# Will this change to a Trainium2 kernel pass its check?

The kernel runs 4 model parts in a row (lintf, samvit, mingru, tinystar) on the 8 cores of one Trainium2 chip. It is written with Tile and Bass and kept as a source tree under src/, which a build step joins into one file. The check builds it, runs it in the instruction-level simulator with the race detector on, and compares the outputs with a reference. The source before the change passes.

## The change

~~~diff
--- a/src/common/arena.py
+++ b/src/common/arena.py
@@ -7,7 +7,7 @@
     "w2": 61440,
     "w3": 11264,
     "w4": 27648,
-    "recv": 16704,
+    "recv": 13632,
     "act": 22528,
 }
 START = {}
--- a/src/common/exchange.py
+++ b/src/common/exchange.py
@@ -26,8 +26,8 @@
     if last:
         trigger.wait_op(last[-1].sem, last[-1].count, "sem-ge")
     return _track(p, arrived, trigger.ins.remote_sem_inc(), dst, sent, pool.remote_dma_broadcast_local_sem_inc, src, ready)
-def gather(p, name, every, mine, ready):
-    return _broadcast(p, name, every, mine, ready, repeat="R p f -> S p R f")
+def gather(p, name, every, mine, ready, pattern="R p f -> S p R f"):
+    return _broadcast(p, name, every, mine, ready, repeat=pattern)
 def scatter(p, name, out, mine, ready, pattern="R p S f -> S p R f", **sizes):
     return _broadcast(p, name, out, mine, ready, rearrange=pattern, sizes=sizes or None)
 def swap(p, *sends):
--- a/src/common/slots.py
+++ b/src/common/slots.py
@@ -1,7 +1,8 @@
 from src.common.arena import pack
 from src.common.isa import BF16
 PLAN = pack("recv", 0, ("l_attend", "t_sum"), [
-    ("l.states", (128, 8, 260), BF16),
+    ("l.shares", (128, 260), BF16),
+    ("l.state", (128, 4, 65), BF16),
     ("l.h2s", (128, 2, 512), BF16),
     ("l.qfar", (128, 2, 512), BF16),
     ("s.other", (128, 384), BF16),
--- a/src/lintf/attend.py
+++ b/src/lintf/attend.py
@@ -1,4 +1,5 @@
 from src.common.elu import elu1
+from src.common.isa import ALU, X
 from src.common.mm import bias_row, chain, rows_by
 from src.common.norm import centred, statistics
 from src.common.turn import bf16, scaled, turn
@@ -17,18 +18,17 @@
         src = bf16(p.bank[bank])
         for n in range(2):
             k = first + n
-            m = scaled(p, lane, t("l.hT")[:, k, :], src[:, n * 128 : n * 128 + 128],
-                       C.column(cols, C.NORM_A, k, C.GAIN), C.column(cols, C.NORM_A, k, C.BIAS), [turned, ready])
-        p.bank[bank].free = m
-        marks.append(m)
+            marks.append(scaled(p, lane, t("l.hT")[:, k, :], src[:, n * 128 : n * 128 + 128],
+                                C.column(cols, C.NORM_A, k, C.GAIN), C.column(cols, C.NORM_A, k, C.BIAS), [turned, ready]))
+        p.bank[bank].free = marks[-1]
     return marks
 def keys_values(p, hT):
     t, rows = p.t, p.t("l.rows")
     ones = p.pool.memset(t("l.v")[:, :, 64:65], 1.0)
     bias = lambda row: (*bias_row(p, rows, row, ALL, 128), p.stream.mark("l.row_k" if row == C.ROW_K else "l.rows"))
-    spin(p, 6, 2)
     kb, vb = p.bank[2], p.bank[3]
-    k = chain(p, kb.ap, rows_by(t("l.hT"), t("l.wk"), ALL) + [bias(C.ROW_K)], [hT, p.stream.mark("l.wk")])
+    steps = [(t("l.hT")[:, i, :], t("l.wk")[:, i, ALL], hT[i]) for i in (0, 2, 1, 3)]
+    k = chain(p, kb.ap, [bias(C.ROW_K)] + steps, [p.stream.mark("l.wk")])
     v = chain(p, vb.ap, rows_by(t("l.hT"), t("l.wv"), ALL) + [bias(C.ROW_V)], [p.stream.mark("l.wv")])
     spin(p, 6, 1)
     k = elu1(p, t("l.k"), kb, t("l.low"), t("l.exp"), k)
@@ -45,6 +45,7 @@
     bank.free = p.dve.after(m).tensor_copy(t("l.mine"), out)
     return bank.free
 def stage(p):
+    p.fold = p.dve.after(p.ident_ready).tensor_reduce(p.t("l.fold"), p.t("ident").rearrange("p (r q) -> p q r", r=8), X, ALU.max)
     spin(p, 6, 8, p.ident_ready)
     hT = norm(p)
     kv = keys_values(p, hT)
--- a/src/lintf/mix.py
+++ b/src/lintf/mix.py
@@ -1,3 +1,4 @@
+from src.common import exchange
 from src.common.elu import elu1
 from src.common.isa import ALU
 from src.common.mm import bias_col, bias_row, chain, cols_by, rows_by
@@ -7,25 +8,26 @@
 from src.lintf import config as C
 ALL = slice(0, 512)
 RESIDUAL = 7
-def queries(p, k):
+def queries(p):
     t, bank = p.t, p.bank[5]
     for j in range(4):
         s = slice(j * 128, j * 128 + 128)
         steps = cols_by(t("l.hT"), t("l.wq"), s) + [bias_col(p, t("l.rows"), C.ROW_Q, s, 128)]
         m = chain(p, bank.ap[:, s], steps, p.stream.mark("l.wq"))
-    return elu1(p, t("l.qT").rearrange("p j r -> p (j r)"), bank, t("l.low"), t("l.exp"), m, k)
+    return m
 def residual(p):
     t = p.t
     columns(p, t("l.cols")[:, C.NORM_M : C.BIAS_UP], [(t("l.wide_m"), FOUR)], 0, p.stream.mark("l.vec"), p.act)
     p.act.copy(t("l.cols")[:, C.BIAS_UP : C.BIAS_UP + 8], t("l.bup"))
     bias = bias_row(p, t("l.rows"), C.ROW_O, ALL, 128)
     return chain(p, p.bank[RESIDUAL].ap, [(t("ident"), t("l.x")), bias], [p.bank[RESIDUAL].free, p.stream.mark("l.rows2")], part="first")
-def summed(p, states):
+def summed(p, mine):
     t, bank = p.t, p.bank[6]
-    out = bank.ap[:, 0:260]
-    m = chain(p, out, [(t("ident"), t("l.states")[:, s, :]) for s in range(8)], [states.there, bank.free])
-    bank.free = p.act.after(m).copy(t("l.state").rearrange("p j f -> p (j f)"), out)
-    return bank.free
+    shares = exchange.scatter(p, "parts", t("l.shares"), t("l.mine").rearrange("p j f -> p (j f)"), mine, "R (S q) f -> S (R q) f", q=16)
+    q = queries(p)
+    m = p.pe.after(shares.there, p.fold, bank.free).matmul(bank.ap[0:16, 0:260], t("l.fold"), t("l.shares"), start=True, stop=True)
+    bank.free = p.dve.after(m).tensor_copy(t("l.sum"), bank.ap[0:16, 0:260])
+    return q, exchange.gather(p, "states", t("l.state").rearrange("p j f -> p (j f)"), t("l.sum"), bank.free, "R q f -> S (R q) f")
 def ratio(p, q, state):
     t, pair = p.t, p.pairs[0]
     for par in range(2):
@@ -47,13 +49,11 @@
     b = p.act.after(high).copy(t("l.mT")[:, 2:4, :], src(3))
     p.bank[2].free, p.bank[3].free = a, b
     return [a, b]
-def stage(p, k, states):
-    q = queries(p, k)
+def stage(p, k, q, states):
+    q = elu1(p, p.t("l.qT").rearrange("p j r -> p (j r)"), p.bank[5], p.t("l.low"), p.t("l.exp"), q, k)
     residual(p)
-    spin(p, 4, 5)
-    state = summed(p, states)
-    spin(p, 4, 1)
-    mT = ratio(p, q, state)
+    spin(p, 4, 4)
+    mT = ratio(p, q, states.there)
     spin(p, 4, 1)
     return chain(p, p.bank[RESIDUAL].ap, rows_by(p.t("l.mT"), p.t("l.wo"), ALL), [mT, p.stream.mark("l.wo")], part="next")
 
--- a/src/lintf/plan.py
+++ b/src/lintf/plan.py
@@ -8,6 +8,7 @@
         ("l.bup", (128, 8), BF16),
         ("l.cols", (128, 24), F32),
         ("l.rows", (5, 512), BF16),
+        ("l.fold", (128, 16), BF16),
     ]),
     *pack("w1", 0, (A, M), [
         ("l.wk", (128, 4, 512), BF16),
@@ -31,7 +32,7 @@
         ("l.k", (128, 512), BF16),
         ("l.v", (128, 8, 65), BF16),
         ("l.mine", (128, 4, 65), BF16),
-        ("l.state", (128, 4, 65), BF16),
+        ("l.sum", (16, 260), BF16),
         ("l.qT", (128, 4, 128), BF16),
         ("l.den", (128, 2, 4, 1), F32),
         ("l.mix", (128, 8, 64), BF16),
--- a/src/schedule.py
+++ b/src/schedule.py
@@ -49,12 +49,13 @@
             consts.make(p)
             nc.gpsimd.remote_dma_hostgen_rebase()
             k, mine = l_attend.stage(p)
-            states = exchange.gather(p, "states", t("l.states"), t("l.mine").rearrange("p j f -> p (j f)"), mine)
+            q, states = l_mix.summed(p, mine)
             s_attend.empty(p)
             p.stream.unpark("s.vec", "s.rows")
-            p.stream.through("s.wk", after=states.here)
-            parts = l_mlp.stage(p, l_mix.stage(p, k, states), lambda: s_attend.ahead(p), lambda: s_attend.prepare(p))
+            p.stream.through("s.wq", after=states.ready)
+            parts = l_mlp.stage(p, l_mix.stage(p, k, q, states), lambda: s_attend.ahead(p), lambda: s_attend.prepare(p))
             norm.roots(p)
+            p.dve.after(states.here)
             rows, ready = l_mlp.send(p, 0, side, parts[0])
             p.stream.through("s.down2", after=rows.ready)
             late = lambda: rest.extend(l_mlp.send(p, 1, side, parts[1]))
~~~

## Review

The diff changes the default-pattern call gather in src/common/exchange.py and adds a second broadcast named parts before the one named states. This read of the file asks which semaphores, counts and waits a broadcast takes, and what the fields here, there and ready of its result stand for.

~~~text
$ cat -n src/common/exchange.py | sed -n '1,70p'
1	from concourse.libnrt import CoreAddress, get_dma_mask_from_physical, logical_to_physical_core_id
2	from concourse.replica_groups import get_cc_xor_peer_info
3	from src.common.isa import GROUP
4	from src.common.lanes import Mark
5	CORES_PER_NODE = 128
6	TO_FIRST = 4 * 16 + 4 * 8
7	class Sent:
8	    def __init__(self, here, there, ready):
9	        self.here, self.there, self.ready = here, there, ready
10	def _semaphores(p, name):
11	    return [p.tc.alloc_semaphore(f"{name}_{end}", fresh=True) for end in ("in", "out")]
12	def _track(p, arrived, n, dst, sent, m, src, ready):
13	    p.foreign += [(arrived, n, dst), (sent, m, src)]
14	    return Sent(Mark(sent, m), Mark(arrived, n), flat(ready))
15	def flat(marks):
16	    if isinstance(marks, (list, tuple)):
17	        return [m for part in marks for m in flat(part)]
18	    return [] if marks is None else [marks]
19	def _broadcast(p, name, dst, src, ready, **how):
20	    arrived, sent = _semaphores(p, name)
21	    pool, last = p.nc.gpsimd, flat(ready)
22	    p.pool.after(last[:-1])
23	    if not p.entered:
24	        how["bir_kernel_barrier"], p.entered = GROUP, True
25	    trigger = pool.remote_dma_broadcast_einops(dst, src, remote_sem=arrived, local_sem=sent, **how)
26	    if last:
27	        trigger.wait_op(last[-1].sem, last[-1].count, "sem-ge")
28	    return _track(p, arrived, trigger.ins.remote_sem_inc(), dst, sent, pool.remote_dma_broadcast_local_sem_inc, src, ready)
29	def gather(p, name, every, mine, ready):
30	    return _broadcast(p, name, every, mine, ready, repeat="R p f -> S p R f")
31	def scatter(p, name, out, mine, ready, pattern="R p S f -> S p R f", **sizes):
32	    return _broadcast(p, name, out, mine, ready, rearrange=pattern, sizes=sizes or None)
33	def swap(p, *sends):
34	    ends = [_semaphores(p, name) for name, *_ in sends]
35	    pool = p.nc.gpsimd
36	    for arm in pool.switch_core_id(n=CORES_PER_NODE):
37	        peer = get_cc_xor_peer_info(arm.logical, 4)
38	        for (arrived, sent), (_, theirs, mine, ready) in zip(ends, sends):
39	            for m in flat(ready):
40	                pool.wait_ge(m.sem, m.count)
41	            pool.remote_dma(theirs, mine, remote_sem=arrived, local_sem=sent, pid=peer.peer_pid, routing_id=peer.peer_routing_id, dma_engine_mask=peer.peer_dma_mask)
42	    n = bin(peer.peer_dma_mask).count("1")
43	    return [_track(p, arrived, n, theirs, sent, n, mine, ready) for (arrived, sent), (_, theirs, mine, ready) in zip(ends, sends)]
44	def share(p, name, slots, mine, ready):
45	    ends = [_semaphores(p, f"{name}{k}") for k in range(2)]
46	    pool, sent = p.nc.gpsimd, ends[0][1]
47	    for arm in pool.switch_core_id(n=CORES_PER_NODE):
48	        peer, self_ = get_cc_xor_peer_info(arm.logical, 4), CoreAddress.from_physical(logical_to_physical_core_id(arm.logical))
49	        slot = 1 - arm.logical % 8 // 4
50	        for m in flat(ready):
51	            pool.wait_ge(m.sem, m.count)
52	        for pid, rid, mask in ((peer.peer_pid, peer.peer_routing_id, peer.peer_dma_mask), (self_.pnc, self_.rid, 0xFFFF & ~peer.peer_dma_mask)):
53	            pool.remote_dma(slots[slot], mine, remote_sem=ends[slot][0], local_sem=sent, pid=pid, routing_id=rid, dma_engine_mask=mask)
54	    n = bin(peer.peer_dma_mask).count("1")
55	    p.foreign += [(ends[k][0], n, slots[k]) for k in range(2)] + [(sent, 16, mine)]
56	    return [Mark(end[0], n) for end in ends], Mark(sent, 16)
57	def to_first(p, name, pieces, ready):
58	    arrived, sent = _semaphores(p, name)
59	    pool = p.nc.gpsimd
60	    for arm in pool.switch_core_id(n=CORES_PER_NODE):
61	        rank = arm.logical % 8
62	        here, there = (logical_to_physical_core_id(k) for k in (arm.logical, arm.logical - rank))
63	        first, mask = CoreAddress.from_physical(there), get_dma_mask_from_physical(here, there)
64	        for m in flat(ready):
65	            pool.wait_ge(m.sem, m.count)
66	        for gathered, mine in pieces:
67	            pool.remote_dma(gathered[rank], mine(rank), remote_sem=arrived, local_sem=sent, pid=first.pnc, routing_id=first.rid, dma_engine_mask=mask)
68	        own = len(pieces) * bin(mask).count("1")
69	        if rank:
70	            pool.nop().then_inc(arrived, len(pieces) * TO_FIRST)
~~~

The file shows two semaphores per broadcast: here waits for the local send (source read), there for arrival, ready for the source's producer. No line of the diff waits for here of the broadcast parts, which reads l.mine. From the plan hunk of the diff: where do l.mine, l.sum and l.fold lie, and until when do they live?

~~~text
$ cat -n src/lintf/plan.py | sed -n '1,60p'
1	from src.common.arena import pack
2	from src.common.isa import BF16, F32
3	A, M, SAMVIT = "l_attend", "l_mlp", "s_mlp"
4	PLAN = [
5	    *pack("const", 1024, (A, M), [
6	        ("l.wide_a", (2, 512), BF16),
7	        ("l.wide_m", (2, 512), BF16),
8	        ("l.bup", (128, 8), BF16),
9	        ("l.cols", (128, 24), F32),
10	        ("l.rows", (5, 512), BF16),
11	    ]),
12	    *pack("w1", 0, (A, M), [
13	        ("l.wk", (128, 4, 512), BF16),
14	        ("l.wv", (128, 4, 512), BF16),
15	        ("l.wq", (128, 4, 512), BF16),
16	        ("l.wo", (128, 4, 512), BF16),
17	        ("l.up", (128, 4, 1024), BF16),
18	        ("l.down", (128, 8, 512), BF16),
19	    ]),
20	    *pack("w1", 32768, (M, SAMVIT), [
21	        ("l.q", (128, 2, 512), BF16),
22	        ("l.y", (128, 2, 512), BF16),
23	    ]),
24	    *pack("w1", 36864, (A, M), [("l.x1z", (128, 2, 512), F32)]),
25	    *pack("act", 0, (A, M), [
26	        ("l.x", (128, 512), BF16),
27	        ("l.xn", (128, 512), BF16),
28	        ("l.hT", (128, 4, 128), BF16),
29	        ("l.low", (128, 512), F32),
30	        ("l.exp", (128, 512), F32),
31	        ("l.k", (128, 512), BF16),
32	        ("l.v", (128, 8, 65), BF16),
33	        ("l.mine", (128, 4, 65), BF16),
34	        ("l.state", (128, 4, 65), BF16),
35	        ("l.qT", (128, 4, 128), BF16),
36	        ("l.den", (128, 2, 4, 1), F32),
37	        ("l.mix", (128, 8, 64), BF16),
38	        ("l.mT", (128, 4, 128), BF16),
39	        ("l.h2T", (128, 4, 128), BF16),
40	        ("l.hid", (128, 2, 8, 128), BF16),
41	    ]),
42	]
~~~

The plan listing shows l.mine and l.state packed in act from offset 0, named for l_attend to l_mlp, and const from offset 1024; it does not show who takes those bytes next. This grep asks where every pack call over src/ places its tiles.

~~~text
$ grep -rnE 'pack\(' src
src/tinystar/plan.py:5:    *pack("const", 4608, ("s_attend", S), [
src/tinystar/plan.py:11:    *pack("const", 15616, (FIRST, S), [
src/tinystar/plan.py:17:    *pack("w4", 0, (FIRST, A), [
src/tinystar/plan.py:21:    *pack("w4", 18432, ("s_mlp", A), [("t.kT", (128, 12, 3, 128), BF16)]),
src/tinystar/plan.py:22:    *pack("w1", 36864, ("m_scan", A), [
src/tinystar/plan.py:27:    *pack("w2", 20480, ("m_scan", S), [
src/tinystar/plan.py:32:    *pack("act", 2048, (A, S), [
src/tinystar/plan.py:47:    *pack("act", 4096, (A, S), [
src/tinystar/plan.py:54:    *pack("w2", 0, (A, S), [
src/tinystar/plan.py:58:    *pack("w2", 9216, (M, S), [
src/samvit/plan.py:5:    *pack("const", 7360, (FIRST, M), [
src/samvit/plan.py:13:    *pack("w2", 0, (FIRST, M), [
src/samvit/plan.py:22:    *pack("w4", 18432, (FIRST, A), [("s.hank", (128, 6, 224), BF16)]),
src/samvit/plan.py:23:    *pack("act", 0, (A, M), [
src/samvit/plan.py:27:    *pack("act", 4096, (A, M), [
src/samvit/plan.py:36:    *pack("act", 11392, (A, A), [
src/samvit/plan.py:40:    *pack("act", 11392, (M, M), [
src/common/slots.py:3:PLAN = pack("recv", 0, ("l_attend", "t_sum"), [
src/common/slots.py:14:]) + pack("const", 5504, ("l_attend", "t_sum"), [("t.all", (96, 8, 96), BF16)])
src/common/arena.py:18:def pack(region, start, span, items):
src/common/consts.py:5:PLAN = pack("const", 0, (FIRST, LAST), [
src/mingru/plan.py:5:    *pack("const", 1024, ("s_attend", M), [
src/mingru/plan.py:13:    *pack("w3", 0, (FIRST, M), [
src/mingru/plan.py:19:    *pack("w1", 0, ("m_scan", M), [
src/mingru/plan.py:24:    *pack("act", 0, (A, T), [("m.y1", (64, 768), BF16)]),
src/mingru/plan.py:25:    *pack("act", 2048, (A, M), [
src/mingru/plan.py:32:    *pack("act", 5120, (A, M), [
src/mingru/plan.py:40:    *pack("act", 12288, (A, T), [
src/lintf/plan.py:5:    *pack("const", 1024, (A, M), [
src/lintf/plan.py:12:    *pack("w1", 0, (A, M), [
src/lintf/plan.py:20:    *pack("w1", 32768, (M, SAMVIT), [
src/lintf/plan.py:24:    *pack("w1", 36864, (A, M), [("l.x1z", (128, 2, 512), F32)]),
src/lintf/plan.py:25:    *pack("act", 0, (A, M), [
~~~

The grep lists the pack calls; the plan in src/samvit/plan.py packs act tiles from 0, 4096 and 11392, in the region that also holds l.mine. It did not show the arena's region bases, as those are no pack call. This read asks how src/common/arena.py turns spans and offsets into memory, what it asserts, and whether it orders successive tenants.

~~~text
$ cat -n src/common/arena.py | sed -n '1,60p'
1	from concourse import mybir
2	from src.common.isa import BF16, F32
3	STAGES = ("l_attend", "l_mlp", "s_attend", "s_mlp", "m_scan", "m_gates", "m_mlp", "t_attend", "t_mlp", "t_sum")
4	SIZES = {
5	    "const": 19968,
6	    "w1": 49152,
7	    "w2": 61440,
8	    "w3": 11264,
9	    "w4": 27648,
10	    "recv": 16704,
11	    "act": 22528,
12	}
13	START = {}
14	for _name, _size in SIZES.items():
15	    START[_name] = sum(SIZES[k] for k in START)
16	TOTAL = sum(SIZES.values())
17	WIDTH = {BF16: 2, F32: 4}
18	def pack(region, start, span, items):
19	    out, at = [], start
20	    for name, shape, dtype in items:
21	        free = WIDTH[dtype]
22	        for n in shape[1:]:
23	            free *= n
24	        out.append((name, START[region] + at, free, shape, dtype, (STAGES.index(span[0]), STAGES.index(span[1]))))
25	        at += (free + 31) // 32 * 32
26	    assert at <= SIZES[region], f"{region}: {at} bytes packed, {SIZES[region]} in the region"
27	    return out
28	def check(plan):
29	    assert len({p[0] for p in plan}) == len(plan), "two tensors of one name"
30	    for i, (a, at, n, _, _, span) in enumerate(plan):
31	        for b, bt, m, _, _, other in plan[:i]:
32	            if at < bt + m and bt < at + n and span[0] <= other[1] and other[0] <= span[1]:
33	                raise AssertionError(f"{a} and {b} share bytes in one stage")
34	class Arena:
35	    def __init__(self, tc, plan, stack):
36	        check(plan)
37	        nc = self.nc = tc.nc
38	        base = (nc.sbuf_base + 63) // 64 * 64
39	        pad = base - nc.sbuf_base
40	        stack.enter_context(nc.sbuf_tensor("arena", [128, TOTAL + pad], mybir.dt.uint8))
41	        self.plan = {p[0]: p for p in plan}
42	        self.base, self.placed = base, {}
43	        self.pairs = [stack.enter_context(nc.psum_tensor(f"pair{i}", [128, 2, 512], F32)) for i in range(4)]
44	    def ap(self, name):
45	        if name not in self.placed:
46	            _, at, _, shape, dtype, _ = self.plan[name]
47	            self.placed[name] = self.nc.alloc_sbuf_tensor_at(name, list(shape), dtype, offset=self.base + at)
48	        t = self.placed[name]
49	        return t[tuple(slice(None) for _ in shape_of(t))]
50	def shape_of(t):
51	    return t.shape
~~~

The grep of pack calls shows src/samvit/plan.py placing act tiles from 0 and from 4096, in the region where l.mine and l.sum of src/lintf/plan.py also lie. Which samvit tiles cover the bytes of l.mine and l.sum, and from which stage does each live?

~~~text
$ cat -n src/samvit/plan.py | sed -n '1,50p'
1	from src.common.arena import pack
2	from src.common.isa import BF16, F32
3	FIRST, A, M = "l_attend", "s_attend", "s_mlp"
4	PLAN = [
5	    *pack("const", 7360, (FIRST, M), [
6	        ("s.wide", (4, 768), BF16),
7	        ("s.tall", (6, 128), BF16),
8	        ("s.cols", (128, 66), F32),
9	        ("s.bup", (128, 12), BF16),
10	        ("s.rows", (3, 768), BF16),
11	        ("s.half", (3, 768), BF16),
12	    ]),
13	    *pack("w2", 0, (FIRST, M), [
14	        ("s.wq", (128, 6, 384), BF16),
15	        ("s.wk", (128, 6, 384), BF16),
16	        ("s.wv", (128, 6, 384), BF16),
17	        ("s.own", (128, 3, 768), BF16),
18	        ("s.far", (128, 3, 768), BF16),
19	        ("s.up", (128, 6, 1536), BF16),
20	        ("s.down", (128, 12, 768), BF16),
21	    ]),
22	    *pack("w4", 18432, (FIRST, A), [("s.hank", (128, 6, 224), BF16)]),
23	    *pack("act", 0, (A, M), [
24	        ("s.xn", (128, 768), BF16),
25	        ("s.mT", (128, 3, 128), BF16),
26	    ]),
27	    *pack("act", 4096, (A, M), [
28	        ("s.hT", (128, 6, 128), BF16),
29	        ("s.qT", (128, 3, 128), BF16),
30	        ("s.kT", (128, 3, 128), BF16),
31	        ("s.v", (128, 6, 64), BF16),
32	        ("s.top", (128, 2, 3), F32),
33	        ("s.pr", (128, 2, 3, 128), BF16),
34	        ("s.prT", (128, 2, 3, 128), BF16),
35	    ]),
36	    *pack("act", 11392, (A, A), [
37	        ("s.shifted", (128, 2, 3, 128), F32),
38	        ("s.inverse", (128, 3, 128), F32),
39	    ]),
40	    *pack("act", 11392, (M, M), [
41	        ("s.xh", (128, 768), F32),
42	        ("s.h2T", (128, 6, 128), BF16),
43	        ("s.hid", (128, 12, 128), BF16),
44	        ("s.part", (128, 768), BF16),
45	    ]),
46	]
~~~

Packed at 32-byte steps, l.mine is bytes 9248 to 9768 and l.sum 9792 to 10312 of act; s.pr begins at 7968 and s.prT at 9504, so both overlap. Nothing in the arena orders tenants. Who writes these tiles, and who waits on states?

~~~text
$ grep -rnE '"s\.prT?"|"s\.other"|states|"l\.(mine|state|low|exp|shares)"|foreign|"const", (1024|4608)|spin\(p, [0-9]+, [0-9]+, ' src
src/tinystar/plan.py:5:    *pack("const", 4608, ("s_attend", S), [
src/samvit/mlp.py:22:    other = t("s.other").rearrange("p (k r) -> p k r", k=3)
src/samvit/mlp.py:30:    spin(p, 4, 2, after=p.steps[0])
src/samvit/mlp.py:31:    spin(p, 4, 2, after=p.steps[1])
src/samvit/mlp.py:40:    spin(p, 4, 4, after=turned[1])
src/samvit/plan.py:33:        ("s.pr", (128, 2, 3, 128), BF16),
src/samvit/plan.py:34:        ("s.prT", (128, 2, 3, 128), BF16),
src/samvit/scores.py:18:    return p.act.after(m).activation(t("s.pr")[:, par, :, :], shifted, FN.Exp)
src/samvit/scores.py:24:        k = (lane if j == 2 else lane.quiet).transpose(dst[:, j, :], t("s.pr")[:, par, j, :], t("ident"))
src/samvit/scores.py:25:    bank.free = p.dve.after(k).tensor_copy(t("s.prT")[:, par, :, :], dst) if par == 0 else p.act.after(k).copy(t("s.prT")[:, par, :, :], dst)
src/samvit/scores.py:42:                m = (lane if last else lane.quiet).matmul(out[par * 64 : par * 64 + 64, j, :], a, t("s.prT")[:, par, j, :], start=True, stop=True)
src/samvit/attend.py:31:    spin(p, 2, 1, after=p.steps[0])
src/schedule.py:52:            states = exchange.gather(p, "states", t("l.states"), t("l.mine").rearrange("p j f -> p (j f)"), mine)
src/schedule.py:55:            p.stream.through("s.wk", after=states.here)
src/schedule.py:56:            parts = l_mlp.stage(p, l_mix.stage(p, k, states), lambda: s_attend.ahead(p), lambda: s_attend.prepare(p))
src/schedule.py:65:            (heads,) = exchange.swap(p, ("heads", t("s.other"), t("s.mT").rearrange("p j r -> p (j r)"), mT))
src/schedule.py:99:                p.foreign += [(m.sem, m.count, p.gathered[name]) for m in h2s.ready]
src/common/slots.py:4:    ("l.states", (128, 8, 260), BF16),
src/common/slots.py:7:    ("s.other", (128, 384), BF16),
src/common/exchange.py:13:    p.foreign += [(arrived, n, dst), (sent, m, src)]
src/common/exchange.py:55:    p.foreign += [(ends[k][0], n, slots[k]) for k in range(2)] + [(sent, 16, mine)]
src/common/exchange.py:74:        p.foreign += [(arrived, len(pieces) * TO_FIRST, gathered), (sent, len(pieces) * 16, mine(0))]
src/common/program.py:34:            self.foreign = []
src/common/program.py:37:            for sem, count, ap in self.foreign:
src/mingru/plan.py:5:    *pack("const", 1024, ("s_attend", M), [
src/lintf/mix.py:16:    return elu1(p, t("l.qT").rearrange("p j r -> p (j r)"), bank, t("l.low"), t("l.exp"), m, k)
src/lintf/mix.py:23:def summed(p, states):
src/lintf/mix.py:26:    m = chain(p, out, [(t("ident"), t("l.states")[:, s, :]) for s in range(8)], [states.there, bank.free])
src/lintf/mix.py:27:    bank.free = p.act.after(m).copy(t("l.state").rearrange("p j f -> p (j f)"), out)
src/lintf/mix.py:35:            m = (lane if j == 3 else lane.quiet).matmul(out[:, j, :], t("l.qT")[lo : lo + 64, j, :], t("l.state")[lo : lo + 64, j, :], start=True, stop=True)
src/lintf/mix.py:50:def stage(p, k, states):
src/lintf/mix.py:54:    state = summed(p, states)
src/lintf/mlp.py:18:    spin(p, 2, 2, after=p.steps[0])
src/lintf/mlp.py:19:    spin(p, 2, 2, after=p.steps[1])
src/lintf/plan.py:5:    *pack("const", 1024, (A, M), [
src/lintf/plan.py:29:        ("l.low", (128, 512), F32),
src/lintf/plan.py:30:        ("l.exp", (128, 512), F32),
src/lintf/plan.py:33:        ("l.mine", (128, 4, 65), BF16),
src/lintf/plan.py:34:        ("l.state", (128, 4, 65), BF16),
src/lintf/attend.py:34:    k = elu1(p, t("l.k"), kb, t("l.low"), t("l.exp"), k)
(42 lines in all)
~~~

The grep shows s.pr written by ACT (scores.py line 18) and half 1 of s.prT by ACT, half 0 by DVE (line 25). Half 1 begins at 10272, so l.sum's last 40 bytes lie under the ACT copy, while the diff puts the wait on DVE. What orders that ACT copy behind DVE?

~~~text
$ cat -n src/samvit/scores.py | sed -n '1,50p'
1	from src.common.isa import ALU, FN, X
2	from src.common.turn import bf16
3	from src.common.warm import spin
4	from src.samvit.attend import EVEN, ODD
5	MIX, SUMS = 7, 3
6	def scores(p, par, qk):
7	    t, lo, bank = p.t, par * 64, p.bank[(EVEN, ODD)[par]]
8	    for j in range(3):
9	        lane = p.pe.after(qk)
10	        m = (lane if j == 2 else lane.quiet).matmul(bank.ap[:, j * 128 : j * 128 + 128], t("s.qT")[lo : lo + 64, j, :], t("s.kT")[lo : lo + 64, j, :], start=False, stop=True, skip_group_check=True)
11	    return m
12	def weights(p, par, m):
13	    t, bank = p.t, p.bank[(EVEN, ODD)[par]]
14	    s = bank.ap[:, 0:384].rearrange("p (j r) -> p j r", j=3)
15	    top, shifted = t("s.top")[:, par, :], t("s.shifted")[:, par, :, :]
16	    m = p.dve.after(m).tensor_reduce(top, s, X, ALU.max)
17	    m = bank.free = p.dve.after(m).tensor_tensor(shifted, s, top.rearrange("p (j a) -> p j a", a=1).to_broadcast([128, 3, 128]), ALU.subtract)
18	    return p.act.after(m).activation(t("s.pr")[:, par, :, :], shifted, FN.Exp)
19	def turned(p, par, m):
20	    t, bank = p.t, p.bank[par]
21	    dst = bf16(bank)[:, 0:384].rearrange("p (j r) -> p j r", j=3)
22	    for j in range(3):
23	        lane = p.pe.after(m, bank.free)
24	        k = (lane if j == 2 else lane.quiet).transpose(dst[:, j, :], t("s.pr")[:, par, j, :], t("ident"))
25	    bank.free = p.dve.after(k).tensor_copy(t("s.prT")[:, par, :, :], dst) if par == 0 else p.act.after(k).copy(t("s.prT")[:, par, :, :], dst)
26	    return bank.free
27	def stage(p, qk, v):
28	    t = p.t
29	    raw = [scores(p, par, qk) for par in range(2)]
30	    spin(p, 4, 3)
31	    raised = [weights(p, par, raw[par]) for par in range(2)]
32	    ready = [turned(p, par, raised[par]) for par in range(2)]
33	    spin(p, 4, 1)
34	    ones, marks = t("ones").to_broadcast([128, 64]), []
35	    for name in (SUMS, MIX):
36	        out = p.bank[name].ap[:, 0:384].rearrange("p (j r) -> p j r", j=3)
37	        for par in range(2):
38	            for j in range(3):
39	                lane = p.pe.after(ready[par], v, p.bank[name].free)
40	                a = ones if name == SUMS else t("s.v")[:, 2 * j + par, :]
41	                last = par == 1 and j == 2
42	                m = (lane if last else lane.quiet).matmul(out[par * 64 : par * 64 + 64, j, :], a, t("s.prT")[:, par, j, :], start=True, stop=True)
43	        marks.append(m)
44	    inverse, view = t("s.inverse"), lambda b: p.bank[b].ap[:, 0:384].rearrange("p (j r) -> p j r", j=3)
45	    m = p.bank[SUMS].free = p.act.after(marks[0]).activation(inverse, view(SUMS), FN.Ln)
46	    m = p.act.after(m).activation(inverse, inverse, FN.Exp, scale=-1.0)
47	    p.bank[MIX].free = p.dve.after(marks[1], m).tensor_tensor(t("s.mT"), view(MIX), inverse, ALU.mult)
48	    return p.bank[MIX].free
~~~

The const rows of mingru and tinystar begin at 1024 and 4608 in the grep. The marks and after calls seen in src/common/exchange.py come from src/common/lanes.py. How does a bare after on DVE bind, and does a lane drop waits as already covered?

~~~text
$ cat -n src/common/lanes.py | sed -n '1,80p'
1	EPOCH = [0]
2	class Mark:
3	    def __init__(self, sem, count):
4	        self.sem, self.count, self.epoch = sem, count, EPOCH[0]
5	class Quiet:
6	    def __init__(self, lane):
7	        self.lane = lane
8	    def __getattr__(self, op):
9	        return lambda *args, **how: self.lane.issue(op, False, args, how)
10	class Lane:
11	    def __init__(self, name, engine, sem):
12	        self.name, self.engine, self.sem = name, engine, sem
13	        self.quiet = Quiet(self)
14	        self.begin()
15	    def begin(self):
16	        self.count, self.covered, self.seen, self.touched = 0, True, {}, {}
17	    def after(self, *marks):
18	        for m in marks:
19	            if isinstance(m, (list, tuple)):
20	                self.after(*m)
21	            elif m is not None and m.epoch == EPOCH[0] and self.seen.get(id(m.sem), 0) < m.count:
22	                self.engine.wait_ge(m.sem, m.count)
23	                self.seen[id(m.sem)] = m.count
24	        return self
25	    def issue(self, op, marked, args, how):
26	        for a in (*args, *how.values()):
27	            tensor = getattr(a, "tensor", None)
28	            if tensor is not None and tensor.name not in self.touched:
29	                self.touched[tensor.name] = a
30	        inst = getattr(self.engine, op)(*args, **how)
31	        self.covered = marked
32	        if not marked:
33	            return None
34	        inst.then_inc(self.sem, 1)
35	        self.count += 1
36	        return Mark(self.sem, self.count)
37	    def __getattr__(self, op):
38	        return lambda *args, **how: self.issue(op, True, args, how)
~~~

The schedule hunk of the diff moves the stream gate from states.here to states.ready and adds a DVE wait. In src/common/exchange.py, lines 12 to 14 feed p.foreign. What does src/schedule.py run, in order, from the start of the kernel to the samvit attend stage, and where do the ahead and prepare lambdas stand?

~~~text
$ cat -n src/schedule.py | sed -n '22,82p'
22	from src.tinystar import keys as t_keys
23	from src.tinystar import loads as t_loads
24	from src.tinystar import mlp as t_mlp
25	from src.tinystar import plan as t_plan
26	from src.tinystar import query as t_query
27	from src.tinystar import total as t_total
28	PLAN = [*consts.PLAN, *slots.PLAN, *l_plan.PLAN, *s_plan.PLAN, *m_plan.PLAN, *t_plan.PLAN]
29	def fill(p, core):
30	    s_small, s_weights = s_loads.batches(p, core)
31	    m_small, gates, m_wo, m_mlp_weights = m_loads.batches(p)
32	    t_small, keys, values, t_first, t_late = t_loads.batches(p, core)
33	    for small in (s_small, m_small, t_small):
34	        p.stream.park(small)
35	    for batches in (s_weights, gates, keys, m_wo, m_mlp_weights, t_first, values, t_late):
36	        p.stream.add(batches)
37	def run(tc, ins, outs):
38	    with ExitStack() as stack, tc.manual_schedule():
39	        p = Program(tc, ins, outs, PLAN, stack)
40	        t, nc = p.t, p.nc
41	        p.stream.add(l_loads.batches(p))
42	        side = nc.vector.snap(nc.vector.partition_id() // 4)
43	        p.gathered = slots.gathered(p)
44	        with p.section("stack"):
45	            p.stream.through("l.rows2")
46	            core = nc.sync.partition_id()
47	            fill(p, core)
48	            norm.roots(p)
49	            consts.make(p)
50	            nc.gpsimd.remote_dma_hostgen_rebase()
51	            k, mine = l_attend.stage(p)
52	            states = exchange.gather(p, "states", t("l.states"), t("l.mine").rearrange("p j f -> p (j f)"), mine)
53	            s_attend.empty(p)
54	            p.stream.unpark("s.vec", "s.rows")
55	            p.stream.through("s.wk", after=states.here)
56	            parts = l_mlp.stage(p, l_mix.stage(p, k, states), lambda: s_attend.ahead(p), lambda: s_attend.prepare(p))
57	            norm.roots(p)
58	            rows, ready = l_mlp.send(p, 0, side, parts[0])
59	            p.stream.through("s.down2", after=rows.ready)
60	            late = lambda: rest.extend(l_mlp.send(p, 1, side, parts[1]))
61	            rest = []
62	            qk, v = s_attend.stage(p, l_mlp.output(p, 0, ready), late)
63	            folds = m_windows.prepare(p)
64	            mT = s_scores.stage(p, qk, v)
65	            (heads,) = exchange.swap(p, ("heads", t("s.other"), t("s.mT").rearrange("p j r -> p (j r)"), mT))
66	            p.stream.through("m.gate1", after=heads.ready)
67	            s_mlp.early(p, mT)
68	            own = lambda rank: t("l.y")[:, 1 - rank // 4, :]
69	            first_out = [(slots.by_rank(p.gathered["y0"]), own)]
70	            other_work = lambda: rest.append(exchange.to_first(p, "y0", first_out, l_mlp.output(p, 1, rest[1])))
71	            p.dve.after(heads.here)
72	            halves, tails = s_mlp.stage(p, heads, other_work)
73	            p.stream.through("m.up0", after=halves.ready)
74	            ready = m_windows.ahead(p)
75	            piece = m_windows.stage(p, folds, ready, halves.there)
76	            p.act.engine.preload_act_table(FN.Silu)
77	            pieces = exchange.gather(p, "pieces", t("m.pieces"), t("m.piece").rearrange("p k r -> p (k r)"), piece)
78	            p.stream.through("m.down0", after=[pieces.here, rows.here, rest[0].here, rest[2]])
79	            y1 = m_windows.rows(p, tails.there)
80	            t_query.ahead(p)
81	            p.dve.after(p.stream.mark("t.vec")).tensor_scalar(t("t.eighth"), t("t.rows")[0:2, :], 0.125, None, ALU.mult)
82	            t_keys.turn(p, range(0, 5), (4, 5, 6, 7))
~~~

Of the last reads, scores.py lines 16 to 25 put both s.prT copies behind DVE's tensor_reduce, lanes.py line 22 emits a bare wait at once, and schedule.py lines 53 to 64 give the order. The diff leaves queries unread in bank 5 across empty: which banks and stream marks do empty, ahead and prepare use?

~~~text
$ cat -n src/samvit/attend.py | sed -n '1,75p'
1	from src.common.isa import ALU, FN
2	from src.common.mm import bias_row, chain, cols_by, rows_by
3	from src.common.norm import centred, statistics
4	from src.common.turn import bf16, scaled, turn
5	from src.common.vectors import JOINED, REPEATED, SIX, columns
6	from src.common.warm import spin
7	from src.samvit import config as C
8	EVEN, ODD = 5, 6
9	Q_BANKS, K_BANKS = (2, 3, 7), (0, 1, 2)
10	def empty(p):
11	    m = p.pool.memset(p.t("l.x1z")[:, 1, :], 0.0)
12	    m = p.pool.after(m).memset(p.t("s.hank")[32:64, :, :], 0.0)
13	    p.empty = p.pool.after(m).memset(p.t("s.hank")[64:128, :, :], 0.0)
14	def ahead(p):
15	    parts = [(p.t("s.wide"), JOINED), (p.t("s.wide"), SIX), (p.t("s.tall"), [slice(0, 128)])]
16	    columns(p, p.t("s.cols")[:, 0 : C.BIAS_UP], parts, 1, p.stream.mark("s.vec"), p.act)
17	    p.act.copy(p.t("s.cols")[:, C.BIAS_UP : C.BIAS_UP + 12], p.t("s.bup"))
18	def prepare(p):
19	    t = p.t
20	    p.dve.after(p.stream.mark("s.rows")).tensor_scalar(t("s.half")[:2, :], t("s.rows")[:2, :], 0.5, None, ALU.mult)
21	def position_bias(p, par, ready):
22	    t, bank = p.t, p.bank[(EVEN, ODD)[par]]
23	    steps = [(t("flip")[:, c : c + 128], t("s.hank")[:, par::2, c : c + 128]) for c in range(0, 128, 32)]
24	    chain(p, bank.ap[:, 0:384], steps, [ready, bank.free, p.empty, p.stream.mark("s.hank")], part="first")
25	def norm(p, rows):
26	    t, cols = p.t, p.t("s.cols")
27	    x = t("l.y")[:, 0:1, :]
28	    root = statistics(p, x, [(slice(None), c) for c in C.CHUNKS], t("stat"), t("mean"), t("root")[:, 0:1], C.EPS, rows)
29	    xn = centred(p, t("s.xn")[:, 0:512].rearrange("p (a f) -> p a f", a=1), x, t("mean"), t("root")[:, 0:1], root)
30	    position_bias(p, 1, rows)
31	    spin(p, 2, 1, after=p.steps[0])
32	    turned = turn(p, t("s.xn")[:, 0:512], (1, 0), (REPEATED[4:6], REPEATED[0:4]), xn)[::-1]
33	    marks = []
34	    for lane, bank, tiles in ((p.dve, 0, range(0, 4)), (p.act, 1, range(4, 6))):
35	        for n, i in enumerate(tiles):
36	            m = scaled(p, lane, t("s.hT")[:, i, :], bf16(p.bank[bank])[:, n * 128 : n * 128 + 128],
37	                       C.column(cols, C.TILES_A, i, C.GAIN_A), C.column(cols, C.TILES_A, i, C.BIAS_A), turned[bank])
38	        p.bank[bank].free = m
39	        marks.append(m)
40	    position_bias(p, 0, turned)
41	    return marks
42	def project(p, hT):
43	    t, cols = p.t, p.t("s.cols")
44	    vb = p.bank[4]
45	    for j in range(3):
46	        s = slice(j * 128, j * 128 + 128)
47	        qb, kb = p.bank[Q_BANKS[j]], p.bank[K_BANKS[j]]
48	        q = chain(p, qb.ap[:, 0:128], cols_by(t("s.hT"), t("s.wq"), s), [hT, p.stream.mark("s.wq"), qb.free])
49	        q = p.dve.after(q).tensor_scalar(t("s.qT")[:, j, :], qb.ap[:, 0:128], cols[:, C.BIAS_Q + j : C.BIAS_Q + j + 1], C.SCALE, ALU.add, ALU.mult)
50	        k = chain(p, kb.ap[:, 0:128], cols_by(t("s.hT"), t("s.wk"), s), [p.stream.mark("s.wk"), kb.free])
51	        k = p.act.after(k).activation(t("s.kT")[:, j, :], kb.ap[:, 0:128], FN.Identity, bias=cols[:, C.BIAS_K + j : C.BIAS_K + j + 1])
52	        qb.free, kb.free = q, k
53	    v = chain(p, vb.ap[:, 0:384], rows_by(t("s.hT"), t("s.wv"), slice(0, 384)) + [bias_row(p, t("s.rows"), C.ROW_V, slice(0, 384), 128)], [p.stream.mark("s.wv", "s.rows"), vb.free])
54	    v = p.dve.after(v).tensor_copy(t("s.v"), vb.ap[:, 0:384].rearrange("p (h f) -> p h f", h=6))
55	    vb.free = v
56	    return [q, k], v
57	def stage(p, rows, gap):
58	    hT = norm(p, rows)
59	    gap()
60	    return project(p, hT)
~~~

These lines show empty running on Pool only (lines 11 to 13), and position_bias taking bank.free of bank 5; whether anything else uses bank 5 in between stays unread; ahead and prepare name the marks s.vec and s.rows. From the attend hunk of the diff: does hT[i] index the mark of tile i, and was bank 2 read earlier, now that the bias row goes first?

~~~text
$ cat -n src/lintf/attend.py | sed -n '1,53p'
1	from src.common.elu import elu1
2	from src.common.mm import bias_row, chain, rows_by
3	from src.common.norm import centred, statistics
4	from src.common.turn import bf16, scaled, turn
5	from src.common.vectors import FOUR, columns
6	from src.common.warm import spin
7	from src.lintf import config as C
8	ALL = slice(0, 512)
9	def norm(p):
10	    t, cols = p.t, p.t("l.cols")
11	    root = statistics(p, t("l.x"), [ALL], t("stat"), t("mean"), t("root")[:, 0:1], C.EPS, p.stream.mark("l.x"))
12	    xn = centred(p, t("l.xn"), t("l.x"), t("mean"), t("root")[:, 0:1], root)
13	    ready = columns(p, cols[:, 0:8], [(t("l.wide_a"), FOUR)], 7, p.stream.mark("l.wide_a"), p.act)
14	    low, high = turn(p, t("l.xn"), (0, 1), (FOUR[0:2], FOUR[2:4]), xn)
15	    marks = []
16	    for lane, bank, turned, first in ((p.dve, 0, low, 0), (p.act, 1, high, 2)):
17	        src = bf16(p.bank[bank])
18	        for n in range(2):
19	            k = first + n
20	            m = scaled(p, lane, t("l.hT")[:, k, :], src[:, n * 128 : n * 128 + 128],
21	                       C.column(cols, C.NORM_A, k, C.GAIN), C.column(cols, C.NORM_A, k, C.BIAS), [turned, ready])
22	        p.bank[bank].free = m
23	        marks.append(m)
24	    return marks
25	def keys_values(p, hT):
26	    t, rows = p.t, p.t("l.rows")
27	    ones = p.pool.memset(t("l.v")[:, :, 64:65], 1.0)
28	    bias = lambda row: (*bias_row(p, rows, row, ALL, 128), p.stream.mark("l.row_k" if row == C.ROW_K else "l.rows"))
29	    spin(p, 6, 2)
30	    kb, vb = p.bank[2], p.bank[3]
31	    k = chain(p, kb.ap, rows_by(t("l.hT"), t("l.wk"), ALL) + [bias(C.ROW_K)], [hT, p.stream.mark("l.wk")])
32	    v = chain(p, vb.ap, rows_by(t("l.hT"), t("l.wv"), ALL) + [bias(C.ROW_V)], [p.stream.mark("l.wv")])
33	    spin(p, 6, 1)
34	    k = elu1(p, t("l.k"), kb, t("l.low"), t("l.exp"), k)
35	    v = p.act.after(v).copy(t("l.v")[:, :, 0:64], vb.ap.rearrange("p (h f) -> p h f", h=8))
36	    vb.free = v
37	    return [k, v, ones]
38	def share(p, kv):
39	    t, bank = p.t, p.bank[4]
40	    out = bank.ap[:, 0:260].rearrange("p (j f) -> p j f", j=4)
41	    for h in range(8):
42	        lo = (h % 2) * 64
43	        lane = p.pe.after(kv)
44	        m = (lane if h == 7 else lane.quiet).matmul(out[lo : lo + 64, h // 2, :], t("l.k")[:, h * 64 : h * 64 + 64], t("l.v")[:, h, :], start=True, stop=True)
45	    bank.free = p.dve.after(m).tensor_copy(t("l.mine"), out)
46	    return bank.free
47	def stage(p):
48	    spin(p, 6, 8, p.ident_ready)
49	    hT = norm(p)
50	    kv = keys_values(p, hT)
51	    return kv[0], share(p, kv)
~~~

The read shows one mark per bank, two in all (lines 16 to 23); the diff appends one per tile, in order 0 to 3. The read also shows norm using banks 0, 1 and 7 by name, and bank 2 first named at line 30; turn, statistics and chain bodies stay unread. The largest open point is that nothing waits for parts.here: do the docs say whether race ordering passes between cores through remote semaphores?

~~~text
$ grep -rnE '[Rr]ace (detector|check|condition)|race.?detect|vector clock|happens.before|(remote_dma_broadcast|remote_sem|local_sem).*(order|read|source|partition|visible|complete|race|inc)' docs
(library or docs, not printed)
~~~

The docs grep did not answer whether race ordering passes between cores through remote semaphores. The ordering of the l.mine send stays open, likely safe through the states arrival. The question for the run is whether the detector accepts that chain across cores.

## Verdict

1. The change replaces one gather of eight states by a scatter of shares, a fold matmul, and a gather of sums. recv shrinks by 3072 bytes (4160 for l.states, 2 x 544 for the new tiles).
2. l.sum keeps l.state's old slot, act 9792 to 10312. s.prT (9504 to 11040) overwrites it. The old s.wk gate waited for states.here; now DVE waits. scores.py lines 16 to 25 put the ACT copy at 10272 behind DVE's tensor_reduce through s.pr and the transpose: closed.
3. l.mine (9248 to 9768) lies under s.pr and s.prT. No hunk waits for parts.here. Arrival of every core's sum (states.there) implies each had received its shares, so the source was read. Whether the detector follows this across cores was not read: open, the heaviest risk.
4. Marks: the norm hunk of the diff in src/lintf/attend.py appends one mark per tile in order 0 to 3, so hT[i] fits. norm names banks 0, 1 and 7, so the early bias write in bank 2 likely meets nothing; turn and statistics were not read.
5. empty runs on Pool only; position_bias takes bank.free of bank 5 (src/samvit/attend.py lines 21 to 24); the banks that l_mlp uses were not read: open, likely sound.
6. The einops patterns and the stream's batch order up to s.wq were not read to the end: open, likely sound.
7. The outcome is likely a pass.

Forecast: passes.

## The check

~~~text
tile_stack_lintf_samvit_mingru_tinystar.py: 46 modules, 1713 lines
Relative error of output 0 in the simulator: 3.418e-03
Relative error of output 1 in the simulator: 4.466e-03
Relative error of output 2 in the simulator: 5.448e-03
Relative error of output 3 in the simulator: 6.459e-03
1 passed
~~~

## What the pass rests on

The run passed, so the open question whether the detector accepts the order for l.mine is answered for this program, without showing why. The bare DVE wait on states.here is the candidate for removal. src/common/program.py line 37, from the earlier grep, goes through p.foreign: when are those send semaphores waited, and could that cover l.sum?

~~~text
$ cat -n src/common/program.py | sed -n '18,70p'
18	        self.pairs = self.arena.pairs
19	        self.bank = [Bank(self.pairs[i // 2][:, i % 2, :]) for i in range(8)]
20	        self.stream = Stream(self)
21	        self.entered = False
22	    def t(self, name):
23	        return self.arena.ap(name)
24	    @contextmanager
25	    def section(self, name):
26	        done = {}
27	        EPOCH[0] += 1
28	        with self.tc.tile_critical(name=name, done=done):
29	            for lane in self.lanes.values():
30	                lane.begin()
31	            for bank in self.bank:
32	                bank.free = None
33	            self.stream.begin()
34	            self.foreign = []
35	            yield
36	            self.stream.finish(done)
37	            for sem, count, ap in self.foreign:
38	                done.setdefault((sem, count), []).append(whole(ap))
39	            for lane in self.lanes.values():
40	                assert lane.covered, f"{name}: the last instructions of {lane.name} raise nothing"
41	                if lane.count:
42	                    done.setdefault((lane.sem, lane.count), []).extend(whole(a) for a in lane.touched.values())
43	def whole(ap):
44	    t = ap.tensor
45	    return t[tuple(slice(None) for _ in t.shape)]
~~~

The same candidate, the line p.dve.after(states.here) of the schedule hunk, is likely the one place in the body of the section that waits for the local send of l.sum. This grep asks where src/ uses the field here of any send, and whether a second wait on states.here exists.

~~~text
$ grep -rnE '\.here|states' src
src/schedule.py:52:            q, states = l_mix.summed(p, mine)
src/schedule.py:55:            p.stream.through("s.wq", after=states.ready)
src/schedule.py:56:            parts = l_mlp.stage(p, l_mix.stage(p, k, q, states), lambda: s_attend.ahead(p), lambda: s_attend.prepare(p))
src/schedule.py:58:            p.dve.after(states.here)
src/schedule.py:72:            p.dve.after(heads.here)
src/schedule.py:79:            p.stream.through("m.down0", after=[pieces.here, rows.here, rest[0].here, rest[2]])
src/schedule.py:93:            t_query.prepare(p, pieces.here)
src/common/exchange.py:9:        self.here, self.there, self.ready = here, there, ready
src/lintf/mix.py:30:    return q, exchange.gather(p, "states", t("l.state").rearrange("p j f -> p (j f)"), t("l.sum"), bank.free, "R q f -> S (R q) f")
src/lintf/mix.py:52:def stage(p, k, q, states):
src/lintf/mix.py:56:    mT = ratio(p, q, states.there)
~~~

The grep shows src/schedule.py line 58 as the only wait over src/ on states.here, and program.py lines 37 and 38 hand p.foreign to the section's done table only after the body. The question is whether the removal of this DVE wait leaves the read of l.sum by the send unordered with the writes of s.prT.

Line 58 of src/schedule.py makes DVE wait until the local send of l.sum (act bytes 9792 to 10312) has read its source. The samvit scores later write s.prT (9504 to 11040) over it: half 0 by DVE and, behind DVE's reductions, half 1 by ACT. Arrival of the other cores' sums does not show that the own sum was sent to all. Without the wait nothing that was read orders the read before these writes, so the race detector should likely name l.sum and s.prT, though values may still be right.

~~~diff
--- a/src/schedule.py
+++ b/src/schedule.py
@@ -55,7 +55,6 @@
             p.stream.through("s.wq", after=states.ready)
             parts = l_mlp.stage(p, l_mix.stage(p, k, q, states), lambda: s_attend.ahead(p), lambda: s_attend.prepare(p))
             norm.roots(p)
-            p.dve.after(states.here)
             rows, ready = l_mlp.send(p, 0, side, parts[0])
             p.stream.through("s.down2", after=rows.ready)
             late = lambda: rest.extend(l_mlp.send(p, 1, side, parts[1]))
~~~

The build likely succeeds and the run ends in a data race: RaceCondition between the remote broadcast's read of l.sum and the DVE or ACT write of s.prT.

~~~text
tile_stack_lintf_samvit_mingru_tinystar.py: 46 modules, 1712 lines
E   concourse.bass_interp.WorkerRaceCondition: Worker process crashed during simulation: 1 (exit code 1), 2 (exit code 1), 3 (exit code 1), 4 (exit code 1), 5 (exit code 1), 6 (exit code 1), 7 (exit code 1), 8 (exit code 1)
E   Worker 1 raised bass_rust.RaceCondition: Single-core race (core 0)
E   WRITE(timed_kernel/s.prT_2216) without proper synchronization with prior op READ(timed_kernel/l.sum_305) that updates states_out to 16, but this WRITE only waited on states_out >= 0. The prior op reads the source of core 0's remote-DMA group 1: 8 of 8 directions arrived; core 0 semaphore 139: arrival value 8, this WRITE is ordered after 16; core 3 semaphore 139: arrival value 12, this WRITE is ordered after 0; core 2 semaphore 139: arrival value 12, this WRITE is ordered after 0; core 5 semaphore 139: arrival value 12, this WRITE is ordered after 0; core 6 semaphore 139: arrival value 12, this WRITE is ordered after 0; core 4 semaphore 139: arrival value 12, this WRITE is ordered after 16; core 7 semaphore 139: arrival value 12, this WRITE is ordered after 0; core 1 semaphore 139: arrival value 12, this WRITE is ordered after 0 (semaphore values counted in increments since the start of the program).
E   Prior Instruction I-308 :  PL RemoteDMABroadcastHostgenTriggerAnt wait:S[lane_dve]>=10 out=[dt.bfloat16@timed_kernel/l.state_307_set:[[260, 128], [1, 260]]] in=[dt.bfloat16@timed_kernel/l.sum_305_set:[[260, 16], [1, 260]]] contiguous_bytes=520 remote_sem=139 remote_sem_name=states_in local_sem_update=SyncUpdate(sync_type='semaphore', id=140, ant_name='states_out', update_mode='sem-add-imm', update_value=16, update_reg=None) src_stride_d=0 src_stride_i=262144 src_stride_j=0 dst_stride_s=4194304 dst_stride_i=262144 dst_stride_j=0 dim_i=16 dim_j=1 dst_shared=False cce=0 cce_dtype=0 replica_group_size=8 port_peer_only=False  layer=timed_kernel
E   Current Instruction I-2217 : DVE TensorCopy wait:S[lane_pe]>=56 out=[dt.bfloat16@timed_kernel/s.prT_2216_set:[[768, 128], [1, 384]]] in=[dt.bfloat16@pair0_set:[[2048, 128], [1, 384]]]  update:S[lane_dve]++1 layer=timed_kernel
E   Prior READ AP: PhysicalAccessPattern(ap=[[260, 16], [1, 260]], offset=0, dtype=dt.bfloat16, dynamic_ap_info=None, memref='timed_kernel/l.sum_305', memsetref='timed_kernel/l.sum_305_set', shape_register=None, bass_ap=None)
E   Current WRITE AP: PhysicalAccessPattern(ap=[[768, 128], [1, 384]], offset=0, dtype=dt.bfloat16, dynamic_ap_info=None, memref='timed_kernel/s.prT_2216', memsetref='timed_kernel/s.prT_2216_set', shape_register=None, bass_ap=None)
E   Shadow view of prior READ:186
E   Shadow view of current WRITE:557
E   Prior Instruction Traceback:
E     File "test_sim_stack_lintf_samvit_mingru_tinystar.py", line 1161, in test_tile_stack_lintf_samvit_mingru_tinystar
E       _rtest()
E     File "test_sim_stack_lintf_samvit_mingru_tinystar.py", line 867, in test_tile_stack_lintf_samvit_mingru_tinystar
E       _ret = tile_stack_lintf_samvit_mingru_tinystar_kernel(tc, ins, outs)
E     File "src/main.py:16, in tile_stack_lintf_samvit_mingru_tinystar_kernel
E       schedule__run(tc, ins, outs)
E     File "src/schedule.py:52, in schedule__run
E       q, states = lintf_mix__summed(p, mine)
E     File "src/lintf/mix.py:30, in lintf_mix__summed
E       return q, common_exchange__gather(p, "states", t("l.state").rearrange("p j f -> p (j f)"), t("l.sum"), bank.free, "R q f -> S (R q) f")
E     File "src/common/exchange.py:30, in common_exchange__gather
E       return common_exchange___broadcast(p, name, every, mine, ready, repeat=pattern)
E     File "src/common/exchange.py:25, in common_exchange___broadcast
E       trigger = pool.remote_dma_broadcast_einops(dst, src, remote_sem=arrived, local_sem=sent, **how)
E     File "concourse/bass.py", line 830, in remote_dma_broadcast_einops
E   Current Instruction Traceback:
E     File "test_sim_stack_lintf_samvit_mingru_tinystar.py", line 1161, in test_tile_stack_lintf_samvit_mingru_tinystar
E       _rtest()
E     File "test_sim_stack_lintf_samvit_mingru_tinystar.py", line 867, in test_tile_stack_lintf_samvit_mingru_tinystar
E       _ret = tile_stack_lintf_samvit_mingru_tinystar_kernel(tc, ins, outs)
E     File "src/main.py:16, in tile_stack_lintf_samvit_mingru_tinystar_kernel
E       schedule__run(tc, ins, outs)
E     File "src/schedule.py:64, in schedule__run
E       mT = samvit_scores__stage(p, qk, v)
E     File "src/samvit/scores.py:32, in samvit_scores__stage
E       ready = [samvit_scores__turned(p, par, raised[par]) for par in range(2)]
E     File "src/samvit/scores.py:25, in samvit_scores__turned
E       bank.free = p.dve.after(k).tensor_copy(t("s.prT")[:, par, :, :], dst) if par == 0 else p.act.after(k).copy(t("s.prT")[:, par, :, :], dst)
E     File "src/common/lanes.py:38, in <lambda>
...
E     File "src/common/lanes.py:30, in issue
E       inst = getattr(self.engine, op)(*args, **how)
E   caused by RuntimeError: in instruction I-2217: OpDebugInfo(OpDebugInfoData { op_name: None, tensorizer_id: None, filename: Some("tile_stack_lintf_samvit_mingru_tinystar.py"), lineno: Some(94), bass_funcname: Some("common_lanes__Lane.issue"), kernel_name: Some("test_tile_stack_lintf_samvit_mingru_tinystar:timed_kernel"), 
E   (The other workers' errors are in this exception's `raised`, and on stderr.)
1 failed
~~~

## Why

Line 58 of src/schedule.py, p.dve.after(states.here), holds DVE until states_out shows that the local send has read l.sum. In src/samvit/scores.py, DVE later writes half 0 of s.prT over bytes of l.sum; half 1, written by ACT, follows DVE's reductions through s.pr and PE's transposes. With line 58 removed, the run ended in RaceCondition: worker 1's message sets DVE's s.prT write against the send's read of l.sum, the write being ordered after the states_in arrivals on cores 0 and 4 but on none of the other six. The diff adds no wait for the local send of parts, which reads l.mine under s.pr and s.prT; states.there likely orders it, which the runs do not isolate.

A wait for states.here ahead of the samvit scores held, at a stream gate before the change and on DVE after it; without it the run failed.

Read before the verdict: src/common/exchange.py:1-70, src/lintf/plan.py:1-60, src/common/arena.py:1-60, src/samvit/plan.py:1-50, src/samvit/scores.py:1-50, src/common/lanes.py:1-80, src/schedule.py:22-82, src/samvit/attend.py:1-75, src/lintf/attend.py:1-53.
